# Will this change to a Trainium2 kernel pass its check?

The kernel runs 3 model parts in a row (gemma270, modernb, openelm) on the 8 cores of one Trainium2 chip. It is written with Tile and Bass and kept as a source tree under src/, which a build step joins into one file. The check builds it, runs it in the instruction-level simulator with the race detector on, and compares the outputs with a reference. The source before the change passes.

## The change

~~~diff
--- a/src/common/stream.py
+++ b/src/common/stream.py
@@ -1,3 +1,4 @@
+from src.common.order import after
 START = 6
 ROW = 640
 class Stream:
@@ -8,11 +9,12 @@
         self.count, self.ring = 0, START
         self.held, self.sent = [], []
         self.waiting, self.live = [], {}
-    def aside(self, queue, name, tile, pieces):
+    def aside(self, queue, name, tile, pieces, behind=()):
         sem = self.core.tc.alloc_semaphore(name)
-        with self.core.tc.tile_critical(name=name, done={(sem, 16 * len(pieces)): [tile]}):
+        with self.core.tc.tile_critical(name=name, done={(sem, 16 * len(pieces)): [tile]}) as section:
             for place, src in pieces:
                 queue.dma_start(out=tile[place] if isinstance(place, tuple) else place, in_=src).then_inc(sem, 16)
+        after(self.core, section, *behind)
     def under_way(self, n):
         self.ring = n
     def into(self, tile, pieces):
--- a/src/gemma270/front.py
+++ b/src/gemma270/front.py
@@ -1,9 +1,9 @@
 from src.common.arena import view
-from src.common.hw import ACT
+from src.common.hw import ACT, ALU
 from src.common.matmul import cols
 from src.common.pipe import Pipe
 from src.gemma270.attend import BANK_KEYS
-from src.gemma270.config import A, B, DIM, EPS, GROUPS, HEAD
+from src.gemma270.config import A, B, DIM, EPS, G_A, G_A2, G_KN, GAINS, HEAD
 from src.gemma270.project import norm_tiles
 from src.gemma270.qkv import KeysValues, Queries, go
 TILES = (0, 1, 2), (3, 4)
@@ -45,6 +45,17 @@
             out, src = self.core.tile(name), view(self.banks[2], 4, ROWS)[:, 2 * j : 2 * j + 2, :].rearrange("p s i -> p i s")
             emit = lambda: self.nc.vector.tensor_copy(out[:].rearrange("p (i s) -> p i s", s=2), src)
             self.pipe.dve(emit, writes=[out], banks=[2])
+    def gain_columns(self):
+        out, rows, gains, v = self.banks[7][:, 256 : 256 + GAINS], self.core.tile("gain_rows"), self.core.tile("gains"), self.nc.vector
+        emit = lambda: self.nc.tensor.matmul(out, rows[:], self.ident[0:GAINS, 0:GAINS], start=True, stop=True)
+        self.pipe.pe(emit, reads=[rows, self.ident], banks=[7])
+        self.pipe.dve(lambda: v.tensor_copy(gains[:, 0:GAINS], out), writes=[gains], banks=[7])
+        def scale():
+            for first, count, scale, shift in ((G_A, 10, DIM**0.5, DIM**0.5), (G_KN, 4, HEAD**0.5, 0.0), (G_A2, 30, DIM**0.5, DIM**0.5)):
+                cut = gains[:, first : first + count]
+                done = v.tensor_scalar(cut, cut, scale, shift, ALU.mult, ALU.add)
+            return done
+        self.pipe.dve(scale, reads=[gains], writes=[gains], single=False)
     def fill(self, n):
         self.pipe.fill(self.banks[SPARE], SPARE, n)
     def run(self):
@@ -53,6 +64,7 @@
             for half in range(2):
                 self.turn_tokens(half)
                 self.columns(half, A)
+            self.gain_columns()
             self.fill(1)
             a.square(), a.scale()
             a.add_up()
@@ -64,7 +76,6 @@
             self.fill(2)
             a.norm()
             a.project_keys()
-            go(pipe, "g.go")
             self.angles()
             b.add_up()
             a.key_square(), a.turn()
@@ -72,6 +83,7 @@
             a.project_values()
             a.key_rstd(), a.combine()
             a.key(), a.value()
+            go(pipe, "g.go")
             b.scale(), b.rstd(), b.norm()
             self.fill(3)
             b.project_keys(), b.project_values()
--- a/src/gemma270/stretches.py
+++ b/src/gemma270/stretches.py
@@ -90,13 +90,16 @@
         kv.key_rstd()
         att.place(1, True)
         kv.combine()
-        go(pipe, "g.go2")
         out.project()
         kv.key()
+        go(pipe, "g.go2")
         kv.value()
         q.project(pipe, 0)
-        finish(out, between=lambda: (q.square(pipe, 0), q.project(pipe, 1), q.square(pipe, 1), pipe.fill(sums, 1, 4)))
-    return pipe.anchors, q
+        turns = [step for part in range(2) for step in q.turn(pipe, part)]
+        finish(out, between=lambda: (turns[0](), q.square(pipe, 0), q.project(pipe, 1), q.square(pipe, 1), pipe.fill(sums, 1, 4)))
+        for step in turns[1:]:
+            step()
+    return pipe.anchors
 class WideAttention(Attention):
     def __init__(self, pipe, i, wide, two, mix):
         places = {4: (wide, 0, 0), 3: (two, 0, 4), 2: (wide, 0, 0)}
@@ -185,13 +188,6 @@
         kv.value()
         q.square(pipe, 0)
     return pipe.anchors, q
-def turn_queries(core, q):
-    pipe = Pipe(core, "g1.turnB")
-    q.adopt(pipe)
-    with pipe.section():
-        for part in range(len(q.places)):
-            for step in q.turn(pipe, part):
-                step()
 def behind_a(core, ffn):
     pipe = Pipe(core, "g1.behindA")
     wide, two = pipe.bank(0, [3 * BANK_KEYS]), pipe.bank(4, [2 * BANK_KEYS])
--- a/src/schedule.py
+++ b/src/schedule.py
@@ -15,7 +15,7 @@
 def buffers():
     shared = [
         Buf("tables", [168], F32, "load", "late"),
-        Buf("gain_rows", [128], BF16, "load", "load", parts=48),
+        Buf("gain_rows", [128], BF16, "load", "g0.front", parts=48),
         Buf("gain_rows2", [128], BF16, "load", "late", parts=40),
         Buf("gains", [88], F32, "load", "end"),
         Buf("ident", [128], BF16, "load", "end"),
@@ -47,9 +47,6 @@
         stream.aside(nc.gpsimd, name, *load)
     weights = g_plan.weights(core.ins, 0)
     stream.queue([x, weights[0], turn, *weights[1:3]])
-    consts.gain_columns(core, gains, 0, g_config.GAINS)
-    root = 640.0**0.5
-    scale_gains(core, [(g_config.G_A, 10, root, root), (g_config.G_KN, 4, 16.0, 0.0), (g_config.G_A2, 30, root, root)])
 def late_tables(core):
     consts.gain_columns(core, core.tile("gain_rows2"), g_config.GAINS, 88)
     scale_gains(core, [(m_config.G_A, 24, 768.0**0.5, 0.0), (o_config.G_M, 12, 1536.0**0.5, 0.0), (o_config.G_KN, 1, 8.0, 0.0)])
@@ -57,7 +54,7 @@
     m_load.key_positions(core)
     m_load.to_columns(core)
     m_load.mask(core)
-PAUSE = 11
+PAUSE = 13
 def gemma(core):
     ex = g_qkv.exchange(core, 0)
     end, queries = g_front.front(core)
@@ -65,7 +62,8 @@
         sent = g_qkv.send(core, 0, g, ex)
     ex.close()
     rows = core.tile("gain_rows2")
-    core.stream.aside(core.nc.gpsimd, "late_gains", rows, consts.gain_pieces(rows, g_config.GAINS, m_config.gain_rows(core.ins) + o_config.gain_rows(core.ins)))
+    pieces = consts.gain_pieces(rows, g_config.GAINS, m_config.gain_rows(core.ins) + o_config.gain_rows(core.ins))
+    core.stream.aside(core.nc.gpsimd, "late_gains", rows, pieces, [sent])
     core.stream.under_way(3)
     core.stream.hold(core.tile("g.go"))
     core.stream.queue([*g_plan.weights(core.ins, 0)[3:], *g_plan.weights(core.ins, 1)[:PAUSE]])
@@ -86,7 +84,7 @@
     core.stream.release(*g_plan.gated_weights(0))
     return ffn, ex
 def second_layer(core, before, ex):
-    _, q = stretches.behind_b(core, 1, before)
+    stretches.behind_b(core, 1, before)
     sent = g_qkv.send(core, 1, B, ex)
     ex.close()
     core.stream.hold(core.tile("g.go2"))
@@ -94,7 +92,6 @@
     core.stream.under_way(2)
     core.stream.queue([*m_plan.weights(core.ins), o_plan.cache(core)[0]])
     core.stream.release("g1.w_k", "g1.w_v", "g1.w_q")
-    stretches.turn_queries(core, q)
     a, b = Ffn(core, 1, A), Ffn(core, 1, B)
     stretches.behind_a(core, a)
     core.stream.release("g1.w_o")
~~~

## Review

The diff adds pipe steps in the front, and their ordering depends on the Pipe class in src/common/pipe.py. How do reads, writes and banks become needs there?

~~~text
$ cat -n src/common/pipe.py | sed -n '1,80p'
1	from contextlib import contextmanager
2	from src.common.hw import BANK_BYTES, BANK_F32, F32, width
3	from src.common.order import after
4	PE, DVE, ACTE = "pe", "dve", "act"
5	class Pipe:
6	    def __init__(self, core, name):
7	        self.core, self.name = core, name
8	        nc = core.nc
9	        self.engines = {PE: nc.tensor, DVE: nc.vector, ACTE: nc.scalar}
10	        if core.pipe_sems is None:
11	            core.pipe_sems = {e: core.tc.alloc_semaphore(f"pipe_{e}") for e in self.engines}
12	        self.sem = core.pipe_sems
13	        self.count = dict.fromkeys(self.engines, 0)
14	        self.seen = {e: dict.fromkeys(self.engines, 0) for e in self.engines}
15	        self.knew = {}
16	        self.parts = {}
17	        self.bank_users = {}
18	        self.bank_tiles = {}
19	        self.used = {}
20	        self.anchors = []
21	    def bank(self, first, shape, dtype=F32):
22	        tile = self.core.arena.bank(first, shape, dtype)
23	        size = width(dtype)
24	        for n in shape:
25	            size *= n
26	        return self.adopt(tile, range(first, first + -(-size // BANK_BYTES)))
27	    def adopt(self, tile, banks):
28	        for b in banks:
29	            self.bank_tiles.setdefault(b, []).append(tile)
30	        return tile
31	    @contextmanager
32	    def section(self, func=None, behind=()):
33	        core, done = self.core, {}
34	        with core.tc.tile_critical(name=self.name, done=done) as section:
35	            if func is not None:
36	                core.act.enter(section, func)
37	            yield
38	            for tile, steps in self.used.values():
39	                for e, n in steps.items():
40	                    done.setdefault((self.sem[e], n), []).append(tile)
41	            for e, n in self.count.items():
42	                if n:
43	                    done.setdefault((self.sem[e], n), [])
44	        after(core, section, *behind)
45	        nc = core.nc
46	        self.anchors = [nc.tensor.nop(), nc.vector.nop(), nc.scalar.nop()]
47	        for x in self.anchors:
48	            after(core, x, section)
49	    def cells(self, item):
50	        tile, part = item if isinstance(item, tuple) else (item, None)
51	        mine = self.parts.setdefault(id(tile), {})
52	        cell = mine.setdefault(part, [None, {}])
53	        return tile, cell, list(mine.values()) if part is None else [cell] + ([mine[None]] if None in mine else [])
54	    def needs(self, e, reads, writes, banks):
55	        out = {}
56	        def want(f, n):
57	            if n > self.seen[e][f]:
58	                out[f] = max(out.get(f, 0), n)
59	        for x in reads:
60	            for writer, _ in self.cells(x)[2]:
61	                if writer and (writer[0] != e or e != PE):
62	                    want(*writer)
63	        for x in writes:
64	            for writer, readers in self.cells(x)[2]:
65	                for f, n in [*([writer] if writer else []), *readers.items()]:
66	                    if f != e or e != PE:
67	                        want(f, n)
68	        for b in banks:
69	            for f, n in self.bank_users.get(b, {}).items():
70	                if f != e:
71	                    want(f, n)
72	        covered = lambda f, n: any(g != f and self.knew[g, m].get(f, 0) >= n for g, m in out.items())
73	        return {f: n for f, n in out.items() if not covered(f, n)}
74	    def step(self, e, emit, reads=(), writes=(), banks=(), single=True):
75	        engine = self.engines[e]
76	        needs = sorted(self.needs(e, reads, writes, banks).items())
77	        for f, n in needs:
78	            for g, m in {**self.knew[f, n], f: n}.items():
79	                self.seen[e][g] = max(self.seen[e][g], m)
80	        carried = needs.pop() if needs and single and e != PE else None
~~~

Pipe.needs at lines 54-73 orders tile cells by reads and writes, exempts same-engine PE pairs, and tracks banks only across engines. What does src/gemma270/front.py place in bank 7?

~~~text
$ cat -n src/gemma270/front.py | sed -n '1,80p'
1	from src.common.arena import view
2	from src.common.hw import ACT
3	from src.common.matmul import cols
4	from src.common.pipe import Pipe
5	from src.gemma270.attend import BANK_KEYS
6	from src.gemma270.config import A, B, DIM, EPS, GROUPS, HEAD
7	from src.gemma270.project import norm_tiles
8	from src.gemma270.qkv import KeysValues, Queries, go
9	TILES = (0, 1, 2), (3, 4)
10	ROWS = 80
11	SPARE = 6
12	class Front:
13	    def __init__(self, core):
14	        self.core, self.nc = core, core.nc
15	        pipe = self.pipe = Pipe(core, "g0.front")
16	        for eps in (DIM * EPS, HEAD * EPS):
17	            core.eps(eps)
18	        self.banks = b = [pipe.bank(i, [BANK_KEYS]) for i in range(8)]
19	        at = lambda i, column=0: (b[i], column, i)
20	        work = lambda g: [core.tile(f"g.work_{x}{g.tag}") for x in "ab"]
21	        self.a = KeysValues(pipe, 0, A, at(3), at(4), at(5), at(3, 64), norm_tiles(core, A.size), work(A))
22	        self.b = KeysValues(pipe, 0, B, at(7), at(6), at(5, 256), at(7, 96), norm_tiles(core, B.size), work(B))
23	        both = [core.tile(f"g.work_{x}Q") for x in "ab"]
24	        self.qa = Queries(core, 0, A, [(b[0], 0)], both)
25	        self.qb = Queries(core, 0, B, [(b[1], 1), (b[2], 2)], both)
26	        self.x_rows, self.turn_rows, self.ident = (core.tile(t) for t in ("g.x_rows", "g.turn_rows", "ident"))
27	    def transposes(self, bank, tile, blocks):
28	        out = view(self.banks[bank], len(blocks), ROWS)
29	        def emit():
30	            for i, block in enumerate(blocks):
31	                done = self.nc.tensor.matmul(out[:, i, :], block, self.ident[0:ROWS, 0:ROWS], start=True, stop=True)
32	            return done
33	        self.pipe.pe(emit, reads=[tile, self.ident], banks=[bank])
34	    def turn_tokens(self, half):
35	        self.transposes(half, self.x_rows, [self.x_rows[:, s, cols(k)] for k in TILES[half] for s in range(2)])
36	    def columns(self, half, g):
37	        tiles, x = TILES[half], self.core.tile("g.x" + g.tag)
38	        src = view(self.banks[half], 2 * len(tiles), ROWS).rearrange("p (k s) i -> p k i s", s=2)[:, :, g.first // 2 : (g.first + g.size) // 2, :]
39	        dst = x[:, tiles[0] : tiles[-1] + 1, :].rearrange("p k (i s) -> p k i s", s=2)
40	        self.pipe.dve(lambda: self.nc.vector.tensor_copy(dst, src), writes=[(x, half)], banks=[half])
41	    def turn_angles(self):
42	        self.transposes(2, self.turn_rows, [self.turn_rows[:, j, s, :] for j in range(2) for s in range(2)])
43	    def angles(self):
44	        for j, name in enumerate(("g.cos", "g.sin")):
45	            out, src = self.core.tile(name), view(self.banks[2], 4, ROWS)[:, 2 * j : 2 * j + 2, :].rearrange("p s i -> p i s")
46	            emit = lambda: self.nc.vector.tensor_copy(out[:].rearrange("p (i s) -> p i s", s=2), src)
47	            self.pipe.dve(emit, writes=[out], banks=[2])
48	    def fill(self, n):
49	        self.pipe.fill(self.banks[SPARE], SPARE, n)
50	    def run(self):
51	        a, b, qa, pipe = self.a, self.b, self.qa, self.pipe
52	        with pipe.section(ACT.Exp):
53	            for half in range(2):
54	                self.turn_tokens(half)
55	                self.columns(half, A)
56	            self.fill(1)
57	            a.square(), a.scale()
58	            a.add_up()
59	            a.rstd()
60	            for half in range(2):
61	                self.columns(half, B)
62	            self.turn_angles()
63	            b.square()
64	            self.fill(2)
65	            a.norm()
66	            a.project_keys()
67	            go(pipe, "g.go")
68	            self.angles()
69	            b.add_up()
70	            a.key_square(), a.turn()
71	            a.key_add_up()
72	            a.project_values()
73	            a.key_rstd(), a.combine()
74	            a.key(), a.value()
75	            b.scale(), b.rstd(), b.norm()
76	            self.fill(3)
77	            b.project_keys(), b.project_values()
78	            b.key_square(), b.turn()
79	            b.key_add_up()
80	            b.key_rstd(), b.combine()
~~~

Part of the change sits in src/gemma270/stretches.py. Which banks do the query steps of behind_b occupy?

~~~text
$ cat -n src/gemma270/stretches.py | sed -n '1,80p'
1	from src.common.hw import ACT
2	from src.common.pipe import Pipe
3	from src.gemma270.attend import BANK_KEYS, Attention
4	from src.gemma270.config import A, B, DIM_TILES
5	from src.gemma270.project import Output, norm_tiles
6	from src.gemma270.qkv import KeysValues, Queries, go
7	def finish(out, before=lambda: None, between=lambda: None):
8	    out.square()
9	    before()
10	    out.add_up()
11	    out.scale()
12	    out.rstd()
13	    between()
14	    out.norm(), out.add()
15	    out.second_square(), out.second()
16	    out.add_up()
17	    out.second_rstd()
18	def first(core, queries):
19	    pipe = Pipe(core, "g0.first")
20	    y, one, two, mix = (pipe.bank(b, [BANK_KEYS]) for b in (3, 4, 5, 6))
21	    att = Attention(pipe, 0, A, {1: (one, 0, 4), 0: (two, 0, 5)}, (0, 7), [(mix, 0, 6), (y, 0, 3)], (y, 508, 3))
22	    out = Output(pipe, 0, A, (y, 0, 3), (two, 0, 5), norm_tiles(core, A.size))
23	    queries.adopt(pipe)
24	    with pipe.section(ACT.Exp):
25	        att.rows()
26	        for b in (1, 0):
27	            att.begin(b)
28	        for part in range(2):
29	            queries.square(pipe, part)
30	        pipe.fill(mix, 6, 6)
31	        for b in (1, 0):
32	            att.exponentials(b)
33	            att.normalize(b)
34	            att.turn(b)
35	            pipe.fill(mix, 6, 3)
36	            att.copy(b, 0), att.copy(b, 1)
37	        for step in [step for part in range(2) for step in queries.turn(pipe, part)]:
38	            step()
39	        for b in (1, 0):
40	            att.finish(b, False)
41	        out.project()
42	        finish(out, lambda: pipe.fill(one, 4, 2), lambda: pipe.fill(one, 4, 9))
43	    return pipe.anchors
44	def behind_b(core, i, ffn):
45	    pipe = Pipe(core, f"g{i}.behindB")
46	    sums, y, one, two, mix = (pipe.bank(b, [BANK_KEYS]) for b in (1, 3, 4, 5, 6))
47	    att = Attention(pipe, i, A, {1: (one, 0, 4), 0: (two, 0, 5)}, (0, 7), [(mix, 0, 6), (y, 0, 3)], (y, 508, 3))
48	    tiles = norm_tiles(core, B.size)
49	    res = ffn.residual(pipe, (sums, 0, 1), tiles)
50	    kv = KeysValues(pipe, i, B, (sums, 128, 1), (one, 0, 4), (ffn.bank, 0, 2), (sums, 256, 1), tiles)
51	    out = Output(pipe, i, A, (y, 0, 3), (two, 0, 5), norm_tiles(core, A.size))
52	    q = Queries(core, i, B, [(mix, 6), (one, 4)])
53	    with pipe.section(ACT.Exp):
54	        res.square()
55	        att.rows()
56	        att.scores(1)
57	        res.add_up()
58	        att.scores(0)
59	        pipe.fill(y, 3, 2)
60	        att.top(1)
61	        res.take()
62	        att.shift(1)
63	        res.scale()
64	        res.rstd()
65	        res.norm()
66	        att.exponentials(1)
67	        att.normalize(1)
68	        att.turn(1)
69	        res.add()
70	        pipe.fill(y, 3, 2)
71	        kv.square()
72	        att.copy(1, 0)
73	        att.top(0), att.shift(0)
74	        att.copy(1, 1)
75	        kv.scale()
76	        att.exponentials(0)
77	        kv.add_up()
78	        kv.rstd()
79	        att.mix(1)
80	        att.normalize(0)
~~~

Query turning moves into behind_b, and front.py imports Queries and go from src/gemma270/qkv.py. Which scratch do its first 80 lines use?

~~~text
$ cat -n src/gemma270/qkv.py | sed -n '1,80p'
1	from src.common import rope
2	from src.common.arena import view
3	from src.common.exchange import Exchange
4	from src.common.hw import ACT, ALU, F32, P
5	from src.common.matmul import chain, cols, project
6	from src.gemma270.config import DIM_TILES, EPS, G_A, G_KN, G_QN, GROUPS, HEAD
7	from src.gemma270.project import Norm
8	def gain_pair(core, first, i):
9	    return core.gain(first + 2 * i), core.gain(first + 2 * i + 1)
10	def exchange(core, i):
11	    return Exchange(core, [core.tile(f"g{i}.{t}{g.tag}") for g in GROUPS for t in ("keys", "vals")], 4)
12	def go(pipe, name):
13	    flag = pipe.core.tile(name)
14	    pipe.dve(lambda: pipe.core.nc.vector.memset(flag[:], 0.0), writes=[flag])
15	class KeysValues(Norm):
16	    def __init__(self, pipe, i, g, sums, key, value, key_sums, tiles, work=None):
17	        super().__init__(pipe, g, sums, tiles)
18	        core, s, n = self.core, f"g{i}.", g.size
19	        self.first_gain = G_A + 5 * i
20	        self.x, self.h, self.k, self.v = (core.tile(t + g.tag) for t in ("g.x", s + "h", s + "k", s + "v"))
21	        self.weights = core.stream[s + "w_k"], core.stream[s + "w_v"]
22	        self.key_view, self.key_bank = view(key[0], 2, n, start=key[1]), key[2]
23	        self.value_view, self.value_bank = value[0][0:n, value[1] : value[1] + HEAD], value[2]
24	        self.key_sum_view, self.key_sum_bank = key_sums[0][:, key_sums[1] : key_sums[1] + n], key_sums[2]
25	        self.tables = core.tile("g.cos"), core.tile("g.sin")
26	        self.key_gains = gain_pair(core, G_KN, i)
27	        self.a, self.b = work or [core.tmp("work_b", [P, 2, n], F32) for _ in range(2)]
28	    def square(self):
29	        self.squares(self.x[:], reads=[self.x])
30	    def scale(self):
31	        self.times(self.z[:], self.z, self.x[:], self.first_gain, reads=[self.x])
32	    def rstd(self):
33	        self.factors()
34	    def norm(self):
35	        self.scaled(self.h)
36	    def project_keys(self):
37	        def emit():
38	            for e in range(2):
39	                done = project(self.core, self.key_view[:, e, :], self.weights[0], cols(e), self.h, DIM_TILES)
40	            return done
41	        self.pipe.pe(emit, reads=[self.h, self.weights[0]], banks=[self.key_bank])
42	    def project_values(self):
43	        emit = lambda: chain(self.core, self.value_view, [(self.h[:, d, :], self.weights[1][:, d, :]) for d in range(DIM_TILES)])
44	        self.pipe.pe(emit, reads=[self.h, self.weights[1]], banks=[self.value_bank])
45	    def project(self):
46	        self.project_keys(), self.project_values()
47	    def key_square(self):
48	        sq = self.sq[:, 0:2, :]
49	        self.pipe.act(lambda: self.nc.scalar.activation(sq, self.key_view, ACT.Square), writes=[self.sq], banks=[self.key_bank])
50	    def key_add_up(self):
51	        def emit():
52	            for e in range(2):
53	                done = self.nc.tensor.matmul(self.key_sum_view, self.ones[:], self.sq[:, e, :], start=e == 0, stop=e == 1)
54	            return done
55	        self.pipe.pe(emit, reads=[self.sq, self.ones], banks=[self.key_sum_bank])
56	    def key_rstd(self):
57	        act, eps = self.nc.scalar, self.core.eps(HEAD * EPS)
58	        self.pipe.act(lambda: act.activation(self.log[:], self.key_sum_view, ACT.Ln, bias=eps), reads=[self.core.tile("eps")], writes=[self.log], banks=[self.key_sum_bank])
59	        self.pipe.act(lambda: act.activation(self.r[:], self.log[:], ACT.Exp, scale=-0.5), reads=[self.log], writes=[self.r])
60	    def turn(self):
61	        x, (cos, sin) = self.key_view, (t[:, self.g.cols] for t in self.tables)
62	        half = lambda t: lambda e: t[:, e, :]
63	        emit = lambda: rope.turned_pair(self.nc.vector, half(self.a), half(self.b), half(x), *self.key_gains, cos, sin)
64	        self.pipe.dve(emit, reads=[*self.tables, self.gains], writes=[self.a, self.b], banks=[self.key_bank], single=False)
65	    def combine(self):
66	        def emit():
67	            for e, op in enumerate((ALU.subtract, ALU.add)):
68	                done = self.nc.vector.tensor_tensor(self.a[:, e, :], self.a[:, e, :], self.b[:, e, :], op)
69	            return done
70	        self.pipe.dve(emit, reads=[self.a, self.b], writes=[self.a], single=False)
71	    def key(self):
72	        emit = lambda: self.nc.vector.tensor_tensor(self.k[:], self.a[:], self.r[:].unsqueeze(1).to_broadcast([P, 2, self.g.size]), ALU.mult)
73	        self.pipe.dve(emit, reads=[self.a, self.r], writes=[self.k])
74	    def value(self):
75	        self.pipe.act(lambda: self.nc.scalar.copy(self.v[:], self.value_view), writes=[self.v], banks=[self.value_bank])
76	def send(core, i, g, ex):
77	    s = f"g{i}."
78	    k, v, all_keys, all_vals = (core.tile(s + t + g.tag) for t in ("k", "v", "keys", "vals"))
79	    ex.gather(all_keys[:].rearrange("p r e n -> p r (e n)"), k[:].rearrange("p e n -> p (e n)"), "R p f -> S p R f", all_keys)
80	    return ex.gather(all_vals[:], v[:], "R (j i) e -> S (R i) j e", all_vals, i=16)
~~~

The printed lines show two open matters: the bank 7 slice of gain_columns and the scratch of Queries.turn inside behind_b. What does Queries.turn use in the rest of src/gemma270/qkv.py?

~~~text
$ cat -n src/gemma270/qkv.py | sed -n '76,150p'
76	def send(core, i, g, ex):
77	    s = f"g{i}."
78	    k, v, all_keys, all_vals = (core.tile(s + t + g.tag) for t in ("k", "v", "keys", "vals"))
79	    ex.gather(all_keys[:].rearrange("p r e n -> p r (e n)"), k[:].rearrange("p e n -> p (e n)"), "R p f -> S p R f", all_keys)
80	    return ex.gather(all_vals[:], v[:], "R (j i) e -> S (R i) j e", all_vals, i=16)
81	class Queries:
82	    def __init__(self, core, i, g, places, work=None):
83	        s = f"g{i}."
84	        self.core, self.g, self.places, self.heads, self.work = core, g, places, 4 // len(places), work
85	        self.h, self.q, self.sq = (core.tile(s + t + g.tag) for t in ("h", "q", "qsq"))
86	        self.weight, self.tables, self.gains = core.stream[s + "w_q"], (core.tile("g.cos"), core.tile("g.sin")), gain_pair(core, G_QN, i)
87	    def view(self, j):
88	        return self.places[j][0][:, 0 : self.heads * 2 * self.g.size].rearrange("p (h e n) -> p h e n", h=self.heads, e=2)
89	    def rows(self, t, j, e):
90	        return t[:, e, :, j * self.heads : (j + 1) * self.heads, :].rearrange("p b h q -> p h b q")
91	    def adopt(self, pipe):
92	        for tile, bank in self.places:
93	            pipe.adopt(tile, [bank])
94	    def project(self, pipe, j, heads=None):
95	        def emit():
96	            for a in heads or range(self.heads):
97	                for e in range(2):
98	                    done = project(self.core, self.view(j)[:, a, e, :], self.weight, cols(2 * (j * self.heads + a) + e), self.h, DIM_TILES)
99	            return done
100	        pipe.pe(emit, reads=[self.h, self.weight], banks=[self.places[j][1]])
101	    def square(self, pipe, j):
102	        def emit():
103	            for e in range(2):
104	                done = self.core.nc.scalar.activation(self.rows(self.sq, j, e), self.view(j)[:, :, e, :].rearrange("p h (b q) -> p h b q", q=32), ACT.Square)
105	            return done
106	        pipe.act(emit, writes=[(self.sq, j)], banks=[self.places[j][1]], single=False)
107	    def turn(self, pipe, j):
108	        v, x, bank, n, heads = self.core.nc.vector, self.view(j), self.places[j][1], self.g.size, self.heads
109	        tables, gains, reads = (t[:, self.g.cols] for t in self.tables), self.gains, [*self.tables, self.core.tile("gains")]
110	        cos, sin = (t.unsqueeze(1).to_broadcast([P, heads, n]) for t in tables)
111	        if self.work:
112	            tiles = self.work
113	            a, b = (t[:, 0 : heads * 2 * n].rearrange("p (h e n) -> p h e n", h=heads, e=2) for t in tiles)
114	        else:
115	            tiles = a, b = [self.core.tmp(t, [P, heads, 2, n], F32) for t in ("work_a", "work_b")]
116	        def products(out, tile, swap, table):
117	            def emit():
118	                for e in range(2):
119	                    f = 1 - e if swap else e
120	                    done = v.scalar_tensor_tensor(out[:, :, e, :], x[:, :, f, :], gains[f], table, ALU.mult, ALU.mult)
121	                return done
122	            pipe.dve(emit, reads=reads, writes=[tile], banks=[bank], single=False)
123	        def combine():
124	            def emit():
125	                for e, op in enumerate((ALU.subtract, ALU.add)):
126	                    split = lambda t: t[:, :, e, :].rearrange("p h (b q) -> p h b q", q=32)
127	                    done = v.tensor_tensor(self.rows(self.q, j, e), split(a), split(b), op)
128	                return done
129	            pipe.dve(emit, reads=tiles, writes=[(self.q, j)], single=False)
130	        return [lambda: products(a, tiles[0], False, cos), lambda: products(b, tiles[1], True, sin), combine]
131	    def guests(self, pipe, parts):
132	        self.adopt(pipe)
133	        return [step for j in parts for step in self.turn(pipe, j)]
~~~

The old behind_b ends its query work in lines past those printed, where finish interleaves with the queries in banks 6 and 4. Which steps stand in src/gemma270/stretches.py from line 80 on?

~~~text
$ cat -n src/gemma270/stretches.py | sed -n '78,157p'
78	        kv.rstd()
79	        att.mix(1)
80	        att.normalize(0)
81	        att.turn(0)
82	        kv.norm()
83	        att.copy(0, 0), att.copy(0, 1)
84	        kv.project()
85	        att.mix(0)
86	        kv.key_square()
87	        att.place(0, False)
88	        kv.key_add_up()
89	        kv.turn()
90	        kv.key_rstd()
91	        att.place(1, True)
92	        kv.combine()
93	        go(pipe, "g.go2")
94	        out.project()
95	        kv.key()
96	        kv.value()
97	        q.project(pipe, 0)
98	        finish(out, between=lambda: (q.square(pipe, 0), q.project(pipe, 1), q.square(pipe, 1), pipe.fill(sums, 1, 4)))
99	    return pipe.anchors, q
100	class WideAttention(Attention):
101	    def __init__(self, pipe, i, wide, two, mix):
102	        places = {4: (wide, 0, 0), 3: (two, 0, 4), 2: (wide, 0, 0)}
103	        super().__init__(pipe, i, B, places, (6, 7), [(mix, 0, 3), (wide, 1024, 2)], (two, 1021, 5))
104	    def run(self, **others):
105	        gap = lambda name: name in others and others[name]()
106	        self.rows()
107	        self.scores(4, 0)
108	        gap("scores")
109	        self.scores(4, 1), self.scores(4, 2)
110	        self.top(4, 0)
111	        gap("top")
112	        self.top(4, 1), self.top(4, 2), self.shift(4)
113	        self.scores(3)
114	        gap("scores3")
115	        self.exponentials(4)
116	        self.top(3), self.shift(3)
117	        gap("top3")
118	        self.normalize(4)
119	        self.exponentials(3)
120	        self.scores(2)
121	        self.turn(4)
122	        self.top(2), self.shift(2)
123	        self.copy(4, 0), self.copy(4, 1)
124	        self.exponentials(2)
125	        self.normalize(3)
126	        gap("normalize3")
127	        self.mix(4)
128	        self.turn(3)
129	        self.normalize(2)
130	        self.place(4, False)
131	        self.copy(3, 0), self.copy(3, 1)
132	        self.turn(2)
133	        self.mix(3)
134	        self.copy(2, 0), self.copy(2, 1)
135	        self.place(3, False)
136	        self.mix(2)
137	        self.place(2, True)
138	def attend_b(core):
139	    pipe = Pipe(core, "g0.attendB")
140	    wide, two, mix = pipe.bank(0, [3 * BANK_KEYS]), pipe.bank(4, [2 * BANK_KEYS]), pipe.bank(3, [BANK_KEYS])
141	    att = WideAttention(pipe, 0, wide, two, mix)
142	    with pipe.section(ACT.Exp):
143	        att.run()
144	    return pipe.anchors
145	def between(core, ffn):
146	    pipe = Pipe(core, "g0.behindA")
147	    kv_sums, y, key, value, res_sums, sums = (pipe.bank(b, [BANK_KEYS]) for b in (1, 2, 4, 5, 6, 7))
148	    tiles = norm_tiles(core, A.size)
149	    res = ffn.residual(pipe, (res_sums, 0, 6), tiles)
150	    out = Output(pipe, 0, B, (y, 0, 2), (sums, 0, 7), norm_tiles(core, B.size))
151	    kv = KeysValues(pipe, 1, A, (kv_sums, 0, 1), (key, 0, 4), (value, 0, 5), (kv_sums, 128, 1), tiles)
152	    q = Queries(core, 1, A, [(ffn.bank, 3)])
153	    with pipe.section(ACT.Exp):
154	        out.project(range(1))
155	        res.square()
156	        res.add_up()
157	        out.project(range(1, DIM_TILES))
~~~

The statistics views of KeysValues for group B stand at columns 0 and 96 of bank 7 and those of Norm are in src/gemma270/project.py. Which columns and tiles does Norm use?

~~~text
$ cat -n src/gemma270/project.py | sed -n '1,80p'
1	from src.common import norms
2	from src.common.arena import view
3	from src.common.hw import ACT, ALU, BF16, F32, P
4	from src.common.matmul import chain, cols
5	from src.gemma270.config import DIM, DIM_TILES, EPS, G_A2, G_M, G_M2
6	def output_bank(core, g):
7	    n = g.size
8	    bank = core.arena.bank(g.out_bank, [DIM_TILES * n])
9	    own = g.sum_bank == g.out_bank
10	    return bank, view(bank, DIM_TILES, n), bank[:, DIM_TILES * n : (DIM_TILES + 1) * n] if own else None
11	def norm_tiles(core, n):
12	    shape = [P, DIM_TILES, n]
13	    return core.tmp("sq", shape, BF16), core.tmp("work_a", shape, F32), core.tmp("rstd_ln", [P, n], F32), core.tmp("rstd", [P, n], F32)
14	class Norm:
15	    def __init__(self, pipe, g, sums, tiles):
16	        core = pipe.core
17	        self.pipe, self.core, self.nc, self.g = pipe, core, core.nc, g
18	        self.sq, self.z, self.log, self.r = tiles
19	        self.shape = [P, DIM_TILES, g.size]
20	        self.sum_view, self.sum_bank = sums[0][:, sums[1] : sums[1] + g.size], sums[2]
21	        self.gains, self.ones = core.tile("gains"), core.tile("ones")
22	    def squares(self, x, reads=(), banks=()):
23	        self.pipe.act(lambda: self.nc.scalar.activation(self.sq[:], x, ACT.Square), reads=reads, writes=[self.sq], banks=banks)
24	    def add_up(self):
25	        def emit():
26	            for k in range(DIM_TILES):
27	                done = self.nc.tensor.matmul(self.sum_view, self.ones[:], self.sq[:, k, :], start=k == 0, stop=k == DIM_TILES - 1)
28	            return done
29	        self.pipe.pe(emit, reads=[self.sq, self.ones], banks=[self.sum_bank])
30	    def times(self, out, tile, x, first_gain, reads=(), banks=()):
31	        emit = lambda: self.nc.vector.tensor_tensor(out, x, self.core.gain_block(first_gain, DIM_TILES, self.g.size), ALU.mult)
32	        self.pipe.dve(emit, reads=[self.gains, *reads], writes=[tile], banks=banks)
33	    def factors(self, out=None):
34	        act, out, eps = self.nc.scalar, self.r if out is None else out, self.core.eps(DIM * EPS)
35	        self.pipe.act(lambda: act.activation(self.log[:], self.sum_view, ACT.Ln, bias=eps), reads=[self.core.tile("eps")], writes=[self.log], banks=[self.sum_bank])
36	        self.pipe.act(lambda: act.activation(out[:], self.log[:], ACT.Exp, scale=-0.5), reads=[self.log], writes=[out])
37	    def scaled(self, out):
38	        emit = lambda: self.nc.vector.tensor_tensor(out[:], self.z[:], self.r[:].unsqueeze(1).to_broadcast(self.shape), ALU.mult)
39	        self.pipe.dve(emit, reads=[self.z, self.r], writes=[out])
40	class Residual(Norm):
41	    def __init__(self, pipe, g, y, sums, first_gain, plus, tiles):
42	        super().__init__(pipe, g, sums, tiles)
43	        (self.y, self.bank), self.first_gain, self.plus = y, first_gain, plus
44	        self.x = self.core.tile("g.x" + g.tag)
45	    def square(self):
46	        self.squares(self.y, banks=[self.bank])
47	    def scale(self):
48	        self.times(self.z[:], self.z, self.y, self.first_gain, banks=[self.bank])
49	    def take(self):
50	        emit = lambda: self.nc.vector.tensor_tensor(self.log[:], self.sum_view, self.plus[:], ALU.add)
51	        self.pipe.dve(emit, reads=[self.plus], writes=[self.log], banks=[self.sum_bank])
52	    def rstd(self):
53	        if self.plus is None:
54	            return self.factors()
55	        act = self.nc.scalar
56	        self.pipe.act(lambda: act.activation(self.log[:], self.log[:], ACT.Ln), reads=[self.log], writes=[self.log])
57	        self.pipe.act(lambda: act.activation(self.r[:], self.log[:], ACT.Exp, scale=-0.5), reads=[self.log], writes=[self.r])
58	    def norm(self):
59	        self.scaled(self.z)
60	    def add(self):
61	        self.pipe.dve(lambda: self.nc.vector.tensor_tensor(self.x[:], self.x[:], self.z[:], ALU.add), reads=[self.x, self.z], writes=[self.x])
62	class Output(Residual):
63	    def __init__(self, pipe, i, g, y, sums, tiles):
64	        view_of = view(y[0], DIM_TILES, g.size, start=y[1])
65	        super().__init__(pipe, g, (view_of, y[2]), sums, G_A2 + 5 * i, None, tiles)
66	        s = f"g{i}."
67	        self.second_gain, self.weight = G_M + 5 * i, self.core.stream[s + "w_o"]
68	        self.mix, self.h, self.r2, self.eps2 = (self.core.tile(s + t + g.tag) for t in ("mix", "h2", "r2", "eps2"))
69	    def project(self, tiles=range(DIM_TILES)):
70	        def emit():
71	            for o in tiles:
72	                done = chain(self.core, self.y[:, o, :], [(self.weight[:, 2 * a + e, cols(o)], self.mix[:, e, a, :]) for a in range(4) for e in range(2)])
73	            return done
74	        self.pipe.pe(emit, reads=[self.mix, self.weight], banks=[self.bank])
75	    def add_normed(self):
76	        self.square(), self.add_up(), self.scale(), self.rstd(), self.norm(), self.add()
77	    def second(self):
78	        self.times(self.h[:], self.h, self.x[:], self.second_gain, reads=[self.x])
79	    def second_square(self):
80	        self.squares(self.x[:], reads=[self.x])
~~~

The lines show Queries.turn allocating work_a and work_b with core.tmp when work is unset, after norm_tiles took work_a. How does tmp allocate, and where are work_a and work_b requested across src/?

~~~text
$ grep -rnE 'def tmp|work_a|work_b|\.tmp\(|scratch|GAINS|^G_|out_bank|sum_bank =|DIM,|HEAD =' src
src/modernb/norm.py:2:from src.modernb.config import DIM, DIM_TILES, EPS, TOKENS
src/modernb/norm.py:10:        self.c, self.z, self.sq = core.tmp("work_b", SHAPE, F32), core.tmp("work_a", SHAPE, F32), core.tmp("sq", SHAPE, BF16)
src/modernb/norm.py:11:        self.log, self.r = core.tmp("rstd_ln", [P, TOKENS], F32), core.tmp("rstd", [P, TOKENS], F32)
src/modernb/norm.py:22:        emit = lambda: self.nc.vector.scalar_tensor_tensor(self.c[:], self.sums[0].unsqueeze(1).to_broadcast(SHAPE), -1.0 / DIM, self.x[:], ALU.mult, ALU.add)
src/modernb/config.py:9:G_A, G_M = 48, 54
src/modernb/attend.py:18:        self.p = [core.tmp("probs", [P, 512], BF16) for _ in range(2)]
src/modernb/attend.py:19:        self.pt = [core.tmp("turned", [P, KEY_TILES, P], BF16) for _ in range(2)]
src/modernb/attend.py:20:        self.stats = core.tmp("m_stats", [P, 3, PAIRS], F32, 1)
src/modernb/qkv.py:17:        self.raw = core.tmp("m_raw", [P, DIM_TILES, TOKENS], BF16)
src/modernb/qkv.py:52:        self.a, self.b = [core.tmp("m_a", PART, F32, 2) for _ in range(2)], [core.tmp("m_b", PART, F32, 2) for _ in range(2)]
src/schedule.py:50:    consts.gain_columns(core, gains, 0, g_config.GAINS)
src/schedule.py:54:    consts.gain_columns(core, core.tile("gain_rows2"), g_config.GAINS, 88)
src/schedule.py:68:    core.stream.aside(core.nc.gpsimd, "late_gains", rows, consts.gain_pieces(rows, g_config.GAINS, m_config.gain_rows(core.ins) + o_config.gain_rows(core.ins)))
src/schedule.py:151:    scratch = stack.enter_context(tc.sbuf_pool(name="scratch", bufs=2))
src/schedule.py:152:    core = core_module.Core(tc, ins, outs, arena, scratch)
src/common/core.py:4:    def __init__(self, tc, ins, outs, arena, scratch):
src/common/core.py:5:        self.tc, self.nc, self.ins, self.outs, self.arena, self.scratch = tc, tc.nc, ins, outs, arena, scratch
src/common/core.py:13:    def tmp(self, tag, shape, dtype, bufs=2):
src/common/core.py:14:        return self.scratch.tile(list(shape), dtype, name=tag, tag=tag, bufs=bufs)
src/common/gated.py:17:        self.source, self.out_bank, self.r, self.n = source, out[1], r, n
src/common/gated.py:21:        self.acts = [core.tmp("act", [P, most, n], BF16) for _ in range(2)]
src/common/gated.py:22:        self.gates = [core.tmp("gate", [P, most, n], F32) for _ in range(2)] if r is not None else []
src/common/gated.py:73:        self.pipe.pe(emit, reads=[(self.hid, t), *s.down_weights], banks=[self.out_bank])
src/common/softmax.py:4:    tops = core.tmp("tops", [P, 4], F32, 3)
src/common/softmax.py:12:    shift = core.tmp("shift", [P, 1], F32, 3)[0:rows]
src/common/softmax.py:23:    totals = core.tmp("totals", [P, 4], F32, 3)
src/common/softmax.py:24:    inv = core.tmp("inv", [P, 1], F32, 3)
src/common/norms.py:9:    log = core.tmp("rstd_ln", [P, size], F32, bufs)
src/common/norms.py:11:        out = core.tmp(tag, [P, size], F32, bufs)
src/common/norms.py:20:    sq = core.tmp(tag, [P, *shape], BF16)
src/common/norms.py:29:    z = core.tmp("work_a", [P, *shape], F32)
src/gemma270/config.py:5:HEAD = 256
src/gemma270/config.py:17:        self.out_bank, self.sum_bank, self.query_banks = banks["out"], banks["sums"], banks["queries"]
src/gemma270/config.py:23:G_A, G_QN, G_KN, G_A2, G_M, G_M2 = 0, 10, 14, 18, 28, 38
src/gemma270/config.py:29:GAINS = 48
src/gemma270/last.py:21:        y, bank = odd(ffn.acc), g.out_bank
src/gemma270/last.py:37:        sums = ffn.bank[:, DIM_TILES * A.size : DIM_TILES * A.size + N], A.out_bank
src/gemma270/project.py:5:from src.gemma270.config import DIM, DIM_TILES, EPS, G_A2, G_M, G_M2
src/gemma270/project.py:8:    bank = core.arena.bank(g.out_bank, [DIM_TILES * n])
src/gemma270/project.py:9:    own = g.sum_bank == g.out_bank
(65 lines in all)
~~~

src/common/core.py line 14 takes work_a and work_b from the scratch pool with bufs=2, and behind_b requests two of each before Queries.turn would ask for two more of each. Which pages in docs/ state when a slot of a pool is released, in particular inside tile_critical?

~~~text
$ grep -rnE 'release|slot|tile_critical|deadlock' docs
(library or docs, not printed)
~~~

The grep pointed in docs/SKILL.md line 168 to 02-tile.md and its sections on critical sections and DMA semaphores. Under which docs path does a page say what an allocation inside tile_critical waits for?

~~~text
$ grep -rnE '(critical|section).*(alloc|bufs|pool\.tile|releas|slot)|(alloc|bufs|pool\.tile|releas).*critical' docs/trainium-docs/programming-models
(library or docs, not printed)
~~~

The grep places the Tile page at docs/trainium-docs/programming-models/02-tile.md, with rules for sections near lines 164-180. The general rule for slots outside sections may be worded without those terms. Which lines of 02-tile.md say when the slot of a tile is free again or when a pool tile with bufs can stop the build?

~~~text
$ grep -rnE 'bufs|hang|deadlock|reuse|slot is free|cycle' docs/trainium-docs/programming-models/02-tile.md
(library or docs, not printed)
~~~

Lines 33 and 48 of 02-tile.md concern shared tags and slots. What do lines 12-66 say a tile beyond bufs waits for?

~~~text
$ cat -n docs/trainium-docs/programming-models/02-tile.md | sed -n '12,66p'
(library or docs, not printed)
~~~

The lines of 02-tile.md say that same-tag tiles share bufs slots and, under tile offsets, that the compile ends with a deadlock message if a single instruction writes a tile that shares bytes with a different tile it reads. Lines 48 and 51 of stretches.py show behind_b taking two work_a before the change. Open question for the run: does the build refuse behind_b for excess work_a and work_b?

## Verdict

1. Gains. front.py now transposes, copies and scales inside g0.front. Bank 7 columns 256-303 lie clear of group B's sums (0 and 96, front.py 22). Pipe.needs (54-73) orders bank, copy, scale and readers. This is closed within the section.
2. Query turning, the heaviest risk. Before, turn_queries was its own section and allocated two work_a and two work_b there (qkv.py 115). Now behind_b's section does so. It already holds work_a twice (norm_tiles, stretches.py 48 and 51) and work_b twice (qkv.py 27, no work passed at line 50). core.tmp gives bufs=2, so the section needs four tiles of each tag in two slots.
3. The third and fourth likely wait for the last use of the first two. Those uses belong to the same tile_critical body, and out.z is used in finish after the allocations. The body would then wait for slots that it holds itself. front.py 20-25 avoids this with fixed work tiles. The slot rule inside a section was inferred, not read.
4. Outcome: deadlock, likely refused by the build.

Forecast: deadlock.

## The check

~~~text
tile_stack_gemma270_modernb_openelm.py: 47 modules, 2430 lines
E   concourse.bass_interp.DeadlockException: Deadlock detected!
E   Tile a_g.last_z_2873 (needed by I-6067, InstRemoteWaitInc from src/common/pipe.py:34) is waiting for a slot of tag 'a_g.last_z' (without tag= or offset=, a tile's tag is its name) of pool 'arena' (bufs=1); live tiles on the bytes of that tag's free slots: a_g.cos_214, a_g.sin_215.
E   Tile a_m.k_3257 (needed by I-6137, InstRemoteWaitInc from src/common/pipe.py:34) is waiting for a slot of tag 'a_m.k' (without tag= or offset=, a tile's tag is its name) of pool 'arena' (bufs=1); live tiles on the bytes of that tag's free slots: a_g.last_sq_2872.
E   Tile w_m.w_gate_2314 (needed by I-5978, InstRemoteWaitInc from src/common/stream.py:25) is waiting for a slot of tag 'w_m.w_gate' (without tag= or offset=, a tile's tag is its name) of pool 'arena' (bufs=1); live tiles on the bytes of that tag's free slots: w_g1.w_k_578, w_g1.w_v_583.
E   Tile w_m.w_up_2866 (needed by I-6044, InstRemoteWaitInc from src/common/stream.py:25) is waiting for a slot of tag 'w_m.w_up' (without tag= or offset=, a tile's tag is its name) of pool 'arena' (bufs=1); live tiles on the bytes of that tag's free slots: w_g1.w_o_594, w_g1.w_q_588, w_g1.w_v_583.
E   Tile w_m.w_down_3201 (needed by I-6087, InstRemoteWaitInc from src/common/stream.py:25) is waiting for a slot of tag 'w_m.w_down' (without tag= or offset=, a tile's tag is its name) of pool 'arena' (bufs=1); live tiles on the bytes of that tag's free slots: w_g1.w_gate0_599, w_g1.w_o_594, w_g1.w_up0_604.
E   Tile w_o.k_past_3207 (needed by I-6092, InstRemoteWaitInc from src/common/stream.py:25) is waiting for a slot of tag 'w_o.k_past' (without tag= or offset=, a tile's tag is its name) of pool 'arena' (bufs=1); live tiles on the bytes of that tag's free slots: w_g1.w_down0_609, w_g1.w_gate1_614, w_g1.w_up0_604.
E   Tile w_o.v_past_3452 (needed by I-6157, InstRemoteWaitInc from src/common/stream.py:25) is waiting for a slot of tag 'w_o.v_past' (without tag= or offset=, a tile's tag is its name) of pool 'arena' (bufs=1); live tiles on the bytes of that tag's free slots: w_g1.w_down1_624, w_g1.w_up1_619.
E   Tile a_m.v_3258 (needed by I-6135, InstRemoteWaitInc from src/common/pipe.py:34) is waiting for a slot of tag 'a_m.v' (without tag= or offset=, a tile's tag is its name) of pool 'arena' (bufs=1); live tiles on the bytes of that tag's free slots: a_g1.h2B_2342.
E   Tile probs_2332 (needed by I-5985, InstRemoteWaitInc from src/common/pipe.py:34) is waiting for a slot of tag 'probs' (without tag= or offset=, a tile's tag is its name) of pool 'scratch' (bufs=2); all of that tag's slots are held by probs_1928, probs_1929.
E   Tile g_rows_2347 (needed by I-5984, InstRemoteWaitInc from src/common/pipe.py:34) is waiting for a slot of tag 'g_rows' (without tag= or offset=, a tile's tag is its name) of pool 'scratch' (bufs=1); all of that tag's slots are held by g_rows_1957.
E   Tile a_g1.r2B_2343 (needed by I-6006, InstRemoteWaitInc from src/common/pipe.py:34) is waiting for a slot of tag 'a_g1.r2B' (without tag= or offset=, a tile's tag is its name) of pool 'arena' (bufs=1); live tiles on the bytes of that tag's free slots: a_g1.hB_1939.
E   Tile turned_2334 (needed by I-5992, InstRemoteWaitInc from src/common/pipe.py:34) is waiting for a slot of tag 'turned' (without tag= or offset=, a tile's tag is its name) of pool 'scratch' (bufs=2); all of that tag's slots are held by turned_1930, turned_1931.
E   Tile a_g1.hidB_2890 (needed by I-6077, InstRemoteWaitInc from src/common/pipe.py:34) is waiting for a slot of tag 'a_g1.hidB' (without tag= or offset=, a tile's tag is its name) of pool 'arena' (bufs=1); live tiles on the bytes of that tag's free slots: a_g1.mixA_1934, a_g1.qA_1378, a_g1.qsqA_1379.
E   Tile a_m.h_3259 (needed by I-6128, InstRemoteWaitInc from src/common/pipe.py:34) is waiting for a slot of tag 'a_m.h' (without tag= or offset=, a tile's tag is its name) of pool 'arena' (bufs=1); live tiles on the bytes of that tag's free slots: a_g1.keysB_1589.
E   Tile a_m.h2_3936 (needed by I-6220, InstRemoteWaitInc from src/common/pipe.py:34) is waiting for a slot of tag 'a_m.h2' (without tag= or offset=, a tile's tag is its name) of pool 'arena' (bufs=1); live tiles on the bytes of that tag's free slots: a_g1.valsB_1590.
E   Tile b6_48_2329 (needed by I-5996, InstRemoteWaitInc from src/common/pipe.py:34) is waiting for a slot of tag 'b6_48' (without tag= or offset=, a tile's tag is its name) of pool 'banks' (bufs=1); live tiles on the bytes of that tag's free slots: b6_41_1925.
E   Tile rstd_2341 (needed by I-6000, InstRemoteWaitInc from src/common/pipe.py:34) is waiting for a slot of tag 'rstd' (without tag= or offset=, a tile's tag is its name) of pool 'scratch' (bufs=2); all of that tag's slots are held by rstd_1938, rstd_1947.
E   Tile sq_2338 (needed by I-6001, InstRemoteWaitInc from src/common/pipe.py:34) is waiting for a slot of tag 'sq' (without tag= or offset=, a tile's tag is its name) of pool 'scratch' (bufs=2); all of that tag's slots are held by sq_1935, sq_1944.
E   Tile b4_47_2323 (needed by I-6004, InstRemoteWaitInc from src/common/pipe.py:34) is waiting for a slot of tag 'b4_47' (without tag= or offset=, a tile's tag is its name) of pool 'banks' (bufs=1); live tiles on the bytes of that tag's free slots: b4_39_1923, b5_40_1924.
E   Tile rstd_ln_2340 (needed by I-6005, InstRemoteWaitInc from src/common/pipe.py:34) is waiting for a slot of tag 'rstd_ln' (without tag= or offset=, a tile's tag is its name) of pool 'scratch' (bufs=2); all of that tag's slots are held by rstd_ln_1937, rstd_ln_1946.
E   Tile work_b_2140 (needed by I-5927, InstRemoteWaitInc from src/common/pipe.py:34) is waiting for a slot of tag 'work_b' (without tag= or offset=, a tile's tag is its name) of pool 'scratch' (bufs=2); all of that tag's slots are held by work_b_1942, work_b_1943.
E   Tile work_a_2139 (needed by I-5926, InstRemoteWaitInc from src/common/pipe.py:34) is waiting for a slot of tag 'work_a' (without tag= or offset=, a tile's tag is its name) of pool 'scratch' (bufs=2); all of that tag's slots are held by work_a_1936, work_a_1945.
E   Tile b7_49_2330 (needed by I-6008, InstRemoteWaitInc from src/common/pipe.py:34) is waiting for a slot of tag 'b7_49' (without tag= or offset=, a tile's tag is its name) of pool 'banks' (bufs=1); live tiles on the bytes of that tag's free slots: b7_43_1927.
E   Tile b0_46_2322 (needed by I-5999, InstRemoteWaitInc from src/common/pipe.py:34) is waiting for a slot of tag 'b0_46' (without tag= or offset=, a tile's tag is its name) of pool 'banks' (bufs=1); live tiles on the bytes of that tag's free slots: b0_42_1926, b1_37_1921, b2_33_1607.
E   Tile b3_44_2320 (needed by I-5990, InstRemoteWaitInc from src/common/pipe.py:34) is waiting for a slot of tag 'b3_44' (without tag= or offset=, a tile's tag is its name) of pool 'banks' (bufs=1); live tiles on the bytes of that tag's free slots: b3_38_192
~~~

## Finding the cause

The message names work_a_2139 and work_b_2140 at I-5926 and I-5927, held by work_a_1936, work_a_1945, work_b_1942 and work_b_1943: the slot cycle expected in behind_b. Which requests and bufs does the complete list of scratch tags across src/ show, so that a spare home of 1536 bytes can be weighed?

~~~text
$ grep -rnE '\.tmp\(' src
src/modernb/norm.py:10:        self.c, self.z, self.sq = core.tmp("work_b", SHAPE, F32), core.tmp("work_a", SHAPE, F32), core.tmp("sq", SHAPE, BF16)
src/modernb/norm.py:11:        self.log, self.r = core.tmp("rstd_ln", [P, TOKENS], F32), core.tmp("rstd", [P, TOKENS], F32)
src/modernb/attend.py:18:        self.p = [core.tmp("probs", [P, 512], BF16) for _ in range(2)]
src/modernb/attend.py:19:        self.pt = [core.tmp("turned", [P, KEY_TILES, P], BF16) for _ in range(2)]
src/modernb/attend.py:20:        self.stats = core.tmp("m_stats", [P, 3, PAIRS], F32, 1)
src/modernb/qkv.py:17:        self.raw = core.tmp("m_raw", [P, DIM_TILES, TOKENS], BF16)
src/modernb/qkv.py:52:        self.a, self.b = [core.tmp("m_a", PART, F32, 2) for _ in range(2)], [core.tmp("m_b", PART, F32, 2) for _ in range(2)]
src/common/gated.py:21:        self.acts = [core.tmp("act", [P, most, n], BF16) for _ in range(2)]
src/common/gated.py:22:        self.gates = [core.tmp("gate", [P, most, n], F32) for _ in range(2)] if r is not None else []
src/common/softmax.py:4:    tops = core.tmp("tops", [P, 4], F32, 3)
src/common/softmax.py:12:    shift = core.tmp("shift", [P, 1], F32, 3)[0:rows]
src/common/softmax.py:23:    totals = core.tmp("totals", [P, 4], F32, 3)
src/common/softmax.py:24:    inv = core.tmp("inv", [P, 1], F32, 3)
src/common/norms.py:9:    log = core.tmp("rstd_ln", [P, size], F32, bufs)
src/common/norms.py:11:        out = core.tmp(tag, [P, size], F32, bufs)
src/common/norms.py:20:    sq = core.tmp(tag, [P, *shape], BF16)
src/common/norms.py:29:    z = core.tmp("work_a", [P, *shape], F32)
src/gemma270/project.py:13:    return core.tmp("sq", shape, BF16), core.tmp("work_a", shape, F32), core.tmp("rstd_ln", [P, n], F32), core.tmp("rstd", [P, n], F32)
src/gemma270/project.py:92:    z = core.tmp("work_a", shape, F32)
src/gemma270/attend.py:14:        self.p = [core.tmp("probs", [P, 1280], BF16) for _ in range(2)]
src/gemma270/attend.py:15:        self.pt = [core.tmp("turned", [P, 10, P], BF16) for _ in range(2)]
src/gemma270/attend.py:16:        self.stats = core.tmp("g_stats", [P, g.blocks, 8], F32)
src/gemma270/attend.py:36:        sums, log, eps = tile[:, at : at + n], core.tmp("g_rows", [P, n], F32, 1), core.eps(HEAD * EPS)
src/gemma270/qkv.py:27:        self.a, self.b = work or [core.tmp("work_b", [P, 2, n], F32) for _ in range(2)]
src/gemma270/qkv.py:115:            tiles = a, b = [self.core.tmp(t, [P, heads, 2, n], F32) for t in ("work_a", "work_b")]
src/openelm/project.py:22:    t = core.tmp("o_scaled2", shape, F32)
src/openelm/attend.py:24:    turn = core.tmp("o_turn", [P, ROWS], BF16)
src/openelm/attend.py:27:    own = core.tmp("o_own", [P, SEQS], BF16)
src/openelm/qkv.py:36:    raw = core.tmp("o_raw", [P, 24], F32)
src/openelm/qkv.py:45:    x = core.tmp("o_normed", [P, 24], BF16)
src/openelm/qkv.py:49:    t = core.tmp("o_turned", [P, 24], F32)
~~~

The earlier grep showed gate tiles in src/common/gated.py line 22 as F32 scratch with the default two bufs, while the slot cycle concerns work_a and work_b. How large is the gate tile?

~~~text
$ cat -n src/common/gated.py | sed -n '1,80p'
1	from src.common.hw import ALU, BANK_F32, BF16, F32, P
2	from src.common.pipe import Pipe
3	LAG = 2
4	class Step:
5	    def __init__(self, tiles, projections, weights, downs, down_weights):
6	        self.tiles, self.projections, self.weights, self.downs, self.down_weights = tiles, projections, weights, downs, down_weights
7	    def groups(self):
8	        sizes = [m for _, m in self.tiles]
9	        cuts = [i for i in range(len(sizes)) if i == 0 or sizes[i] != sizes[i - 1]] + [len(sizes)]
10	        return [(slice(a, b), sizes[a]) for a, b in zip(cuts, cuts[1:])]
11	def places(pipe, banks):
12	    return [(pipe.bank(b, [BANK_F32]), 0, b) for b in banks]
13	class Gated:
14	    def __init__(self, pipe, steps, n, ring, hid, func, source, out, r=None):
15	        core = pipe.core
16	        self.pipe, self.nc, self.steps, self.ring, self.hid, self.func = pipe, core.nc, steps, ring, hid, func
17	        self.source, self.out_bank, self.r, self.n = source, out[1], r, n
18	        most = max(len(s.tiles) for s in steps)
19	        pipe.adopt(out[0], [out[1]])
20	        self.views = [[self.view(t, len(s.tiles), j) for j in range(2)] for t, s in enumerate(steps)]
21	        self.acts = [core.tmp("act", [P, most, n], BF16) for _ in range(2)]
22	        self.gates = [core.tmp("gate", [P, most, n], F32) for _ in range(2)] if r is not None else []
23	        self.projected = [set() for _ in steps]
24	    def view(self, t, k, j):
25	        tile, at, _ = self.ring[t % len(self.ring)]
26	        return tile[:, at : at + k * 2 * self.n].rearrange("p (f j n) -> p f j n", f=k, j=2)[:, :, j, :]
27	    def bank(self, t):
28	        return self.ring[t % len(self.ring)][2]
29	    def project(self, t, tiles=None):
30	        s, pe = self.steps[t], self.nc.tensor
31	        tiles = [f for f in (range(len(s.tiles)) if tiles is None else tiles) if f not in self.projected[t]]
32	        self.projected[t].update(tiles)
33	        def emit():
34	            for f in tiles:
35	                m = s.tiles[f][1]
36	                for j in range(2):
37	                    pairs = s.projections[f][j]
38	                    for i, (lhsT, rhs) in enumerate(pairs):
39	                        mm = pe.matmul(self.views[t][j][0:m, f, :], lhsT, rhs, start=i == 0, stop=i == len(pairs) - 1)
40	            return mm
41	        if tiles:
42	            self.pipe.pe(emit, reads=[self.source, *s.weights], banks=[self.bank(t)])
43	    def scale(self, t):
44	        if self.r is not None:
45	            k = len(self.steps[t].tiles)
46	            gate = self.gates[t % 2]
47	            emit = lambda: self.nc.vector.tensor_tensor(gate[:, 0:k, :], self.views[t][0], self.r[:].unsqueeze(1).to_broadcast([P, k, self.n]), ALU.mult)
48	            self.pipe.dve(emit, reads=[self.r], writes=[gate], banks=[self.bank(t)])
49	    def activate(self, t):
50	        s, act, scaled = self.steps[t], self.acts[t % 2], self.r is not None
51	        src = self.gates[t % 2] if scaled else self.views[t][0]
52	        def emit():
53	            for cut, m in s.groups():
54	                op = self.nc.scalar.activation(act[0:m, cut, :], src[0:m, cut, :], self.func)
55	            return op
56	        self.pipe.act(emit, reads=[src] if scaled else [], writes=[act], banks=[] if scaled else [self.bank(t)], single=len(s.groups()) == 1)
57	    def multiply(self, t):
58	        s, act = self.steps[t], self.acts[t % 2]
59	        def emit():
60	            for cut, m in s.groups():
61	                f = s.tiles[cut.start][0]
62	                op = self.nc.vector.tensor_tensor(self.hid[0:m, f : f + cut.stop - cut.start, :], act[0:m, cut, :], self.views[t][1][0:m, cut, :], ALU.mult)
63	            return op
64	        self.pipe.dve(emit, reads=[act], writes=[(self.hid, t)], banks=[self.bank(t)], single=len(s.groups()) == 1)
65	    def lower(self, t):
66	        s, pe, last = self.steps[t], self.nc.tensor, len(self.steps) - 1
67	        def emit():
68	            for f, triples in enumerate(s.downs):
69	                for o, (out, lhsT, rhs) in enumerate(triples):
70	                    stop = t == last and f == len(s.downs) - 1
71	                    mm = pe.matmul(out, lhsT, rhs, start=t + f + o == 0, stop=stop, skip_group_check=True)
72	            return mm
73	        self.pipe.pe(emit, reads=[(self.hid, t), *s.down_weights], banks=[self.out_bank])
74	    def run(self, guests=()):
75	        n, guests = len(self.steps), list(guests)
76	        for t in range(n + LAG):
77	            if t < n:
78	                self.project(t)
79	            if t >= LAG:
80	                self.lower(t - LAG)
~~~

Stretches.py lines 90 to 102 hold the changed tail of behind_b. What do the lines around it look like now?

~~~text
$ cat -n src/gemma270/stretches.py | sed -n '44,104p'
44	def behind_b(core, i, ffn):
45	    pipe = Pipe(core, f"g{i}.behindB")
46	    sums, y, one, two, mix = (pipe.bank(b, [BANK_KEYS]) for b in (1, 3, 4, 5, 6))
47	    att = Attention(pipe, i, A, {1: (one, 0, 4), 0: (two, 0, 5)}, (0, 7), [(mix, 0, 6), (y, 0, 3)], (y, 508, 3))
48	    tiles = norm_tiles(core, B.size)
49	    res = ffn.residual(pipe, (sums, 0, 1), tiles)
50	    kv = KeysValues(pipe, i, B, (sums, 128, 1), (one, 0, 4), (ffn.bank, 0, 2), (sums, 256, 1), tiles)
51	    out = Output(pipe, i, A, (y, 0, 3), (two, 0, 5), norm_tiles(core, A.size))
52	    q = Queries(core, i, B, [(mix, 6), (one, 4)])
53	    with pipe.section(ACT.Exp):
54	        res.square()
55	        att.rows()
56	        att.scores(1)
57	        res.add_up()
58	        att.scores(0)
59	        pipe.fill(y, 3, 2)
60	        att.top(1)
61	        res.take()
62	        att.shift(1)
63	        res.scale()
64	        res.rstd()
65	        res.norm()
66	        att.exponentials(1)
67	        att.normalize(1)
68	        att.turn(1)
69	        res.add()
70	        pipe.fill(y, 3, 2)
71	        kv.square()
72	        att.copy(1, 0)
73	        att.top(0), att.shift(0)
74	        att.copy(1, 1)
75	        kv.scale()
76	        att.exponentials(0)
77	        kv.add_up()
78	        kv.rstd()
79	        att.mix(1)
80	        att.normalize(0)
81	        att.turn(0)
82	        kv.norm()
83	        att.copy(0, 0), att.copy(0, 1)
84	        kv.project()
85	        att.mix(0)
86	        kv.key_square()
87	        att.place(0, False)
88	        kv.key_add_up()
89	        kv.turn()
90	        kv.key_rstd()
91	        att.place(1, True)
92	        kv.combine()
93	        out.project()
94	        kv.key()
95	        go(pipe, "g.go2")
96	        kv.value()
97	        q.project(pipe, 0)
98	        turns = [step for part in range(2) for step in q.turn(pipe, part)]
99	        finish(out, between=lambda: (turns[0](), q.square(pipe, 0), q.project(pipe, 1), q.square(pipe, 1), pipe.fill(sums, 1, 4)))
100	        for step in turns[1:]:
101	            step()
102	    return pipe.anchors
103	class WideAttention(Attention):
104	    def __init__(self, pipe, i, wide, two, mix):
~~~

The gate size depends on how src/gemma270/ffn.py builds the gated object. Which sizes does it pass to the gated object?

~~~text
$ cat -n src/gemma270/ffn.py | sed -n '1,60p'
1	from src.common.gated import Gated, Step, places
2	from src.common.hw import ACT
3	from src.common.matmul import cols
4	from src.common.pipe import Pipe
5	from src.gemma270.config import DIM_TILES, G_M2, HIDDEN_BANKS, HIDDEN_TILES
6	from src.gemma270.project import Residual, add_normed, output_bank
7	class Ffn:
8	    def __init__(self, core, i, g):
9	        self.core, self.i, self.g = core, i, g
10	        self.bank, self.acc, self.sums = output_bank(core, g)
11	        self.end = None
12	    def gated(self, pipe, ring):
13	        g, s = self.g, f"g{self.i}."
14	        h, hid, r = (self.core.tile(s + t + g.tag) for t in ("h2", "hid", "r2"))
15	        steps = [self.step(range(t, t + g.hidden_step), h, hid) for t in range(0, HIDDEN_TILES, g.hidden_step)]
16	        return Gated(pipe, steps, g.size, ring, hid, ACT.Gelu_apprx_tanh, h, (self.bank, g.out_bank), r)
17	    def section(self, guests=None):
18	        pipe = Pipe(self.core, f"g{self.i}.ffn{self.g.tag}")
19	        gated = self.gated(pipe, places(pipe, HIDDEN_BANKS))
20	        with pipe.section(gated.func):
21	            gated.run(guests(pipe) if guests else ())
22	        self.end = pipe.anchors
23	        return self
24	    def step(self, tiles, h, hid):
25	        c, s, w = tiles[0] // 4, f"g{self.i}.", self.core.stream
26	        gate, up, down = (w[f"{s}w_{kind}{c}"] for kind in ("gate", "up", "down"))
27	        projections = [[[(x[:, k, cols(f % 4)], h[:, k, :]) for k in range(DIM_TILES)] for x in (gate, up)] for f in tiles]
28	        downs = [[(self.acc[:, o, :], down[:, f % 4, cols(o)], hid[:, f, :]) for o in range(DIM_TILES)] for f in tiles]
29	        return Step([(f, 128) for f in tiles], projections, [gate, up], downs, [down])
30	    def residual(self, pipe, sums, tiles):
31	        plus = self.core.tile(f"g{self.i}.eps2{self.g.tag}")
32	        pipe.adopt(self.bank, [self.g.out_bank])
33	        return Residual(pipe, self.g, (self.acc, self.g.out_bank), sums, G_M2 + 5 * self.i, plus, tiles)
34	    def add(self, **how):
35	        plus = self.core.tile(f"g{self.i}.eps2{self.g.tag}")
36	        add_normed(self.core, self.g, self.acc, self.sums, self.end[0], G_M2 + 5 * self.i, plus, **how)
~~~

The step views of gated.py line 26 need k·2·n columns of one bank, so the gate tile's size stays likely below the 1536 bytes, that is 384 columns of F32, that a part of the queries needs; gates are no home without growth. Which value of PART and TOKENS gives the size of m_a and m_b?

~~~text
$ grep -rnE '^ *(PART|TOKENS|SHAPE|KEY_TILES|PAIRS|ROWS|DIM_TILES|DIM|HIDDEN_STEP|A, B|A =|B =|CORES|HALF|BATCH).*=' src
src/main.py:3:CORES = ("core_a", "core_b", "hbm")
src/modernb/norm.py:3:SHAPE = [P, DIM_TILES, TOKENS]
src/modernb/config.py:1:TOKENS = 64
src/modernb/config.py:2:DIM = 768
src/modernb/config.py:3:DIM_TILES = 6
src/modernb/config.py:4:PAIRS = 6
src/modernb/config.py:6:KEY_TILES = 4
src/modernb/qkv.py:7:HALF = DIM_TILES // 2
src/modernb/qkv.py:8:PART = [P, HALF, TOKENS]
src/common/hw.py:5:CORES = 8
src/gemma270/config.py:2:DIM_TILES = 5
src/gemma270/config.py:3:DIM = 640
src/gemma270/config.py:8:TOKENS = 160
src/gemma270/config.py:18:A = Group("A", 0, 64, 4, out=3, sums=3, queries=(6,))
src/gemma270/config.py:19:B = Group("B", 64, 96, 2, out=2, sums=1, queries=(6, 2))
src/gemma270/front.py:10:ROWS = 80
src/openelm/config.py:2:DIM = 1536
src/openelm/config.py:3:DIM_TILES = 12
src/openelm/config.py:4:HALF_TILES = 6
src/openelm/config.py:11:ROWS = 36
src/openelm/cache.py:4:PAIRS = [((c, 0), (c, 1)) for c in range(3)] + [((0, 2), (1, 2)), ((2, 2),)]
~~~

The alternative home is a fixed buffer of stage g1.behindB. Which buffers are declared, with sizes and stages?

~~~text
$ grep -rnE 'Buf\(' src
src/modernb/plan.py:8:        Buf("m.turn_rows", [2, 4, 32], BF16, "late", "late", parts=n),
src/modernb/plan.py:9:        Buf("m.turn_raw", [2, 32], BF16, "load", "late", parts=n),
src/modernb/plan.py:10:        Buf("m.cos", [n], F32, "late", "m.qkv"),
src/modernb/plan.py:11:        Buf("m.sin", [n], F32, "late", "m.qkv"),
src/modernb/plan.py:12:        Buf("m.key_pos", [512], I32, "late", "late"),
src/modernb/plan.py:13:        Buf("m.gap", [512], F32, "late", "late"),
src/modernb/plan.py:14:        Buf("m.mask", [512], BF16, "late", "m.att"),
src/modernb/plan.py:15:        Buf("m.x", [DIM_TILES, n], BF16, "g1.postB", "m.att"),
src/modernb/plan.py:16:        Buf("m.x1", [DIM_TILES, n], F32, "m.att", "m.ffn"),
src/modernb/plan.py:17:        Buf("m.xb", [DIM_TILES, n], BF16, "m.att", "m.att"),
src/modernb/plan.py:18:        Buf("m.h", [DIM_TILES, n], BF16, "m.qkv", "m.qkv"),
src/modernb/plan.py:19:        Buf("m.k", [DIM_TILES, n], BF16, "m.qkv", "o.att"),
src/modernb/plan.py:20:        Buf("m.v", [768], BF16, "m.qkv", "o.att", parts=n),
src/modernb/plan.py:21:        Buf("m.q", [DIM_TILES, 2, n], BF16, "g1.behindA", "m.att"),
src/modernb/plan.py:22:        Buf("m.keys", [8, DIM_TILES, n], BF16, "g1.ffnB", "m.att"),
src/modernb/plan.py:23:        Buf("m.vals", [4, 768], BF16, "g1.ffnB", "m.att"),
src/modernb/plan.py:24:        Buf("m.mix", [DIM_TILES, n], BF16, "m.att", "m.att"),
src/modernb/plan.py:25:        Buf("m.h2", [DIM_TILES, n], BF16, "m.att", "m.ffn"),
src/modernb/plan.py:26:        Buf("m.hid", [HIDDEN_TILES, n], BF16, "m.ffn", "m.ffn"),
src/modernb/plan.py:27:        Buf("m.y", [DIM_TILES, n], BF16, "m.ffn", "end"),
src/modernb/plan.py:28:        Buf("m.y_rows", [768], BF16, "m.ffn", "end", parts=n),
src/schedule.py:17:        Buf("tables", [168], F32, "load", "late"),
src/schedule.py:18:        Buf("gain_rows", [128], BF16, "load", "g0.front", parts=48),
src/schedule.py:19:        Buf("gain_rows2", [128], BF16, "load", "late", parts=40),
src/schedule.py:20:        Buf("gains", [88], F32, "load", "end"),
src/schedule.py:21:        Buf("ident", [128], BF16, "load", "end"),
src/schedule.py:22:        Buf("ones", [128], BF16, "load", "end"),
src/schedule.py:23:        Buf("zeros", [512], BF16, "load", "end"),
src/schedule.py:24:        Buf("head_ones", [128], BF16, "load", "end"),
src/schedule.py:25:        Buf("turn", [128], BF16, "late", "end"),
src/schedule.py:26:        Buf("owner", [40], BF16, "late", "end"),
src/schedule.py:27:        Buf("mine", [8], F32, "load", "end"),
src/schedule.py:28:        Buf("where", [2], F32, "load", "late"),
src/schedule.py:29:        Buf("eps", [8], F32, "load", "end"),
src/gemma270/plan.py:14:        Buf("g.x_rows", [2, 640], BF16, "load", "g0.front", parts=80),
src/gemma270/plan.py:15:        Buf("g.turn_rows", [2, 2, 128], BF16, "load", "g0.front", parts=80),
src/gemma270/plan.py:16:        Buf("g.cos", [n], F32, "load", "g1.behindA"),
src/gemma270/plan.py:17:        Buf("g.sin", [n], F32, "load", "g1.behindA"),
src/gemma270/plan.py:18:        Buf("g.key_pos", [256], I32, "load", "g0.front"),
src/gemma270/plan.py:19:        Buf("g.mask", [256], BF16, "load", "g1.behindA"),
(86 lines in all)
~~~

The group sizes A and B decide the bytes of a part of the queries and, with hidden_step, those of a gate tile, and src/gemma270/config.py was named by grep for GAINS and the bank table. What sizes do A and B have?

~~~text
$ cat -n src/gemma270/config.py | sed -n '1,45p'
1	LAYERS = 2
2	DIM_TILES = 5
3	DIM = 640
4	HEADS = 4
5	HEAD = 256
6	HIDDEN_TILES = 16
7	EPS = 1e-6
8	TOKENS = 160
9	class Group:
10	    def __init__(self, tag, first, size, hidden_step, **banks):
11	        self.tag, self.first, self.size = tag, first, size
12	        self.cols = slice(first, first + size)
13	        self.blocks = size // 32
14	        self.first_block = first // 32
15	        self.key_tiles = size // 16
16	        self.hidden_step = hidden_step
17	        self.out_bank, self.sum_bank, self.query_banks = banks["out"], banks["sums"], banks["queries"]
18	A = Group("A", 0, 64, 4, out=3, sums=3, queries=(6,))
19	B = Group("B", 64, 96, 2, out=2, sums=1, queries=(6, 2))
20	GROUPS = (A, B)
21	HIDDEN_BANKS = (0, 1, 7)
22	KEY_BANK, VALUE_BANK = 4, 5
23	G_A, G_QN, G_KN, G_A2, G_M, G_M2 = 0, 10, 14, 18, 28, 38
24	def gain_row(ins, name, first, count):
25	    return ins[f"gemma270_{name}"].rearrange("l (k p) -> (l k) p", p=128), first, count, 1
26	def gain_rows(ins):
27	    names = ("g_a", G_A, 10), ("g_qn", G_QN, 4), ("g_kn", G_KN, 4), ("g_a2", G_A2, 10), ("g_m", G_M, 10), ("g_m2", G_M2, 10)
28	    return [gain_row(ins, *x) for x in names]
29	GAINS = 48
~~~

Config.py gives group B size 96, so a part of two heads needs 384 F32 columns, 1536 bytes; PART of 3 by 64 F32, 768 bytes, is too small. A fixed pair of buffers for g1.behindB mirrors the g0 pair in plan.py line 26. Does the check pass when behind_b uses such a pair for both parts?

The message names work_a_2139 (I-5926), whose two slots are held by work_a_1936 and work_a_1945, and work_b_2140 (I-5927), held by work_b_1942 and work_b_1943. The holders come from behind_b: norm_tiles at stretches.py 48 and 51 takes work_a twice, KeysValues at line 50 takes work_b twice (qkv.py 27). The change added line 98, where Queries.turn, without work, takes one more of each for each part (qkv.py 115), so the section asks for four in bufs=2. Before, turn_queries was a section of its own and came later. The other slots named in the message, such as probs and the banks, likely wait behind this cycle.

~~~diff
--- a/src/gemma270/plan.py
+++ b/src/gemma270/plan.py
@@ -24,6 +24,7 @@
         Buf("g.last_log", [64], F32, "g1.ffnB", "g1.postB"),
         Buf("g.last_r", [64], F32, "g1.ffnB", "g1.postB"),
         *(Buf(f"g.work_{x}Q", [512], F32, "g0.front", "g0.first") for x in "ab"),
+        *(Buf(f"g1.work_{x}Q", [384], F32, "g1.behindB", "g1.behindB") for x in "ab"),
     ]
     for g in GROUPS:
         b += [Buf(f"g.work_{x}{g.tag}", [2, g.size], F32, "g0.front", "g0.front") for x in "ab"]
--- a/src/gemma270/stretches.py
+++ b/src/gemma270/stretches.py
@@ -49,7 +49,7 @@
     res = ffn.residual(pipe, (sums, 0, 1), tiles)
     kv = KeysValues(pipe, i, B, (sums, 128, 1), (one, 0, 4), (ffn.bank, 0, 2), (sums, 256, 1), tiles)
     out = Output(pipe, i, A, (y, 0, 3), (two, 0, 5), norm_tiles(core, A.size))
-    q = Queries(core, i, B, [(mix, 6), (one, 4)])
+    q = Queries(core, i, B, [(mix, 6), (one, 4)], [core.tile(f"g{i}.work_{x}Q") for x in "ab"])
     with pipe.section(ACT.Exp):
         res.square()
         att.rows()
~~~

The build likely no longer reports the slot cycle, since behind_b then takes two work_a and two work_b, as many as bufs allows. The check likely passes. A remaining risk is that 3072 more fixed bytes in g1.behindB shift the layout or shrink the weight ring.

~~~text
tile_stack_gemma270_modernb_openelm.py: 47 modules, 2431 lines
Relative error of output 0 in the simulator: 5.278e-03
Relative error of output 1 in the simulator: 6.068e-03
Relative error of output 2 in the simulator: 6.617e-03
1 passed
~~~

The fix was run again with one part left out at a time (lines of the changed kernel):
- src/gemma270/plan.py:27: needed; without it: E   KeyError: 'g1.work_aQ'
- src/gemma270/stretches.py:52: needed; without it: E   concourse.bass_interp.DeadlockException: Deadlock detected!

## Why

The change moves `Queries.turn` from `turn_queries`, a section of its own, into the `behind_b` section of src/gemma270/stretches.py. There `norm_tiles`, called twice, already takes two `work_a`, and `KeysValues` two `work_b`; turning both parts adds two of each, while `core.tmp` gives these two tags two slots each. Tile's scheduler stopped the build: `work_a_2139` waited for slots held by `work_a_1936` and `work_a_1945`, `work_b_2140` for those held by `work_b_1942` and `work_b_1943`. With one fixed pair, `g1.work_aQ` and `g1.work_bQ`, serving both parts, the check passed; without line 52, which passes that pair, a deadlock came back. The runs do not isolate whether one tag alone would have stopped the build.

In `behind_b`, four `work_a` and four `work_b` tiles over two slots per tag failed, while two of each held.

Read before the verdict: src/common/pipe.py:1-80, src/gemma270/front.py:1-80, src/gemma270/stretches.py:1-80, src/gemma270/qkv.py:1-80, src/gemma270/qkv.py:76-150, src/gemma270/stretches.py:78-157, src/gemma270/project.py:1-80, docs/trainium-docs/programming-models/02-tile.md:12-66.
